# Will this change to a Trainium2 kernel pass its check?

The kernel runs 3 model parts in a row (vith, stable3, phimoe) on the 8 cores of one Trainium2 chip. It is written with Tile and Bass and kept as a source tree under src/, which a build step joins into one file. The check builds it, runs it in the instruction-level simulator with the race detector on, and compares the outputs with a reference. The source before the change passes.

## The change

~~~diff
--- a/src/phimoe/plan.py
+++ b/src/phimoe/plan.py
@@ -31,10 +31,10 @@
     "inbox4": (200576, (128, 8, 256), BF, 8, 9),
     "res": (198528, (128, 2, 256), BF, 7, 9),
     "y2": (199552, (128, 2, 256), BF, 8, 9),
-    "part4": (143360, (128, 2, 2048), BF, 8, 9),
-    "yx2": (151552, (128, 2048), BF, 8, 9),
-    "extra": (155648, (128, 2048), BF, 8, 9),
-    "back2": (159744, (128, 256), BF, 8, 9),
+    "part4": (133120, (128, 2, 2048), BF, 8, 9),
+    "yx2": (141312, (128, 2048), BF, 8, 9),
+    "extra": (145408, (128, 2048), BF, 8, 9),
+    "back2": (149504, (128, 256), BF, 8, 9),
 }
 EARLY = ["g_p", "b_p", "gates", "gates_all"]
 FIRST = [f"gate0{i}" for i in range(PIECES)] + [f"gate1{i}" for i in range(PIECES - 2)]
--- a/src/phimoe/route.py
+++ b/src/phimoe/route.py
@@ -25,10 +25,11 @@
         pe.matmul(ps[:, 72:88], T.one_all[:], T.chosen_all[:, i], start=i == 0, stop=i == 1)
     pe.matmul(ps[:, 8:72], T.one_all[:], T.upper[:, :64], start=True, stop=True).then_inc(s.d_full, 1)
     dve.wait_ge(s.d_full, d + 1)
-    dve.tensor_copy(T.route[:, :4], ps[:, :4])
-    dve.tensor_reduce(T.count[:], ps[:, 72:88], AX.X, OP.max).then_inc(s.gate, 1)
+    dve.tensor_scalar(T.route[:, :4], ps[:, :4], 50.0, None, OP.add)
+    dve.tensor_reduce(T.route[:, 4:5], ps[:, 72:88], AX.X, OP.max)
     dve.tensor_copy(T.route[:, 8:], ps[:, 8:72]).then_inc(s.d_free, 1)
     dve.wait_ge(s.d_free, d + 1)
+    dve.tensor_scalar(T.count[:], T.route[:, 4:5], 50.0, None, OP.add).then_inc(s.gate, 1)
     seat(k).then_inc(s.gate, 1)
     return d + 1
 def seat(k):
~~~

## Review

The diff moves part4, yx2, extra and back2 down by 10240 bytes in src/phimoe/plan.py and reworks route.py. Which tiles, with which phases, does the table in src/phimoe/plan.py place around byte 133120?

~~~text
$ cat -n src/phimoe/plan.py | sed -n '1,80p'
1	from concourse import mybir
2	from src.common.types import BF, F32
3	from src.phimoe.config import PIECES
4	TENSORS = {
5	    "gates": (8352, (128, 2, 2), BF, 0, 8),
6	    "gates_all": (8896, (128, 2, 16), BF, 0, 8),
7	    "chosen_all": (8960, (128, 2, 16), BF, 4, 8),
8	    "gates_f": (11808, (128, 4), F32, 4, 8),
9	    "chosen": (11840, (128, 4), F32, 4, 8),
10	    "chosen_b": (11872, (128, 4), BF, 4, 8),
11	    "count": (11904, (128, 1), mybir.dt.int32, 4, 8),
12	    "route": (11936, (128, 72), F32, 4, 8),
13	    "pick": (12224, (128, 2, 128), BF, 4, 8),
14	    "pick_g": (12736, (128, 2, 128), BF, 4, 8),
15	    "back": (13248, (128, 256), BF, 4, 8),
16	    "w_gate0": (75776, (128, 16, 448), BF, 3, 8),
17	    "w_gate1": (90112, (128, 12, 448), BF, 3, 8),
18	    "w_gate1b": (100864, (128, 4, 448), BF, 4, 8),
19	    "w_upm": (104448, (128, 2, 16, 448), BF, 4, 8),
20	    "w_dn_b": (62720, (128, 3, 2048), BF, 7, 8),
21	    "w_dn_a": (31744, (128, 4, 2048), BF, 8, 8),
22	    "h": (58624, (64, 2048), BF, 7, 7),
23	    "hall": (190336, (128, 2, 2048), BF, 7, 8),
24	    "hid_rows": (4768, (128, 512), BF, 8, 8),
25	    "sg": (48128, (128, 448), F32, 8, 8),
26	    "hid4": (29696, (128, 4, 128), BF, 8, 8),
27	    "hxT": (25600, (128, 16, 128), BF, 8, 8),
28	    "yx": (53504, (128, 2048), BF, 8, 9),
29	    "backs0": (50944, (128, 8, 128), BF, 6, 9),
30	    "backs1": (162816, (128, 8, 128), BF, 6, 9),
31	    "inbox4": (200576, (128, 8, 256), BF, 8, 9),
32	    "res": (198528, (128, 2, 256), BF, 7, 9),
33	    "y2": (199552, (128, 2, 256), BF, 8, 9),
34	    "part4": (143360, (128, 2, 2048), BF, 8, 9),
35	    "yx2": (151552, (128, 2048), BF, 8, 9),
36	    "extra": (155648, (128, 2048), BF, 8, 9),
37	    "back2": (159744, (128, 256), BF, 8, 9),
38	}
39	EARLY = ["g_p", "b_p", "gates", "gates_all"]
40	FIRST = [f"gate0{i}" for i in range(PIECES)] + [f"gate1{i}" for i in range(PIECES - 2)]
41	MIDDLE = [f"gate1{i}" for i in range(PIECES - 2, PIECES)] + [f"up{x}{i}" for i in range(2) for x in range(2)]
42	MIDDLE_B = [f"up{x}{i}" for i in range(2, PIECES) for x in range(2)]
43	LATE_B = [f"dn1{j}" for j in range(3)]
44	LATE_A = [f"dn0{j}{h}" for j in range(3) for h in range(2)] + ["dn03", "dn13"]
~~~

The table of src/phimoe/plan.py gives offset, shape, type and two phases; w_upm ends at 104448 + 2*16*448*2 = 133120, exactly where the new part4 begins, but those lines do not show how the phases are read. The new range is 133120 to 149504 + 512 = 150016. Which other offsets in src/ lie from 100000 to 159999, and so could reach into it?

~~~text
$ grep -rnE '\b1[0-5][0-9]{4}\b' src
src/stable3/plan.py:8:    "raw3": (101376, (128, 3, 2, 10, 320), BF, 0, 3),
src/stable3/plan.py:18:    "qkT3": (133120, (128, 8, 512), BF, 5, 7),
src/stable3/plan.py:19:    "qk3": (141312, (128, 4, 8, 128), BF, 5, 7),
src/stable3/plan.py:20:    "v3": (149504, (128, 4, 4, 81), BF, 5, 7),
src/stable3/plan.py:21:    "part3": (152576, (128, 2, 2560), BF, 6, 7),
src/vith/plan.py:15:    "w_up": (139776, (128, 10, 640), BF, 0, 4),
src/vith/plan.py:16:    "w_down": (152576, (128, 5, 1280), BF, 0, 5),
src/phimoe/plan.py:18:    "w_gate1b": (100864, (128, 4, 448), BF, 4, 8),
src/phimoe/plan.py:19:    "w_upm": (104448, (128, 2, 16, 448), BF, 4, 8),
src/phimoe/plan.py:34:    "part4": (143360, (128, 2, 2048), BF, 8, 9),
src/phimoe/plan.py:35:    "yx2": (151552, (128, 2048), BF, 8, 9),
src/phimoe/plan.py:36:    "extra": (155648, (128, 2048), BF, 8, 9),
src/phimoe/plan.py:37:    "back2": (159744, (128, 256), BF, 8, 9),
~~~

Tiles in the new range are qkT3 (133120), qk3 (141312), v3 (149504), all listed 5 to 7, and w_up (139776) of vith; raw3 of stable3 (101376 to 139776, listed 0 to 3) also reaches into it. w_down and part3, both from 152576, lie above the new range. Where are these tiles and part4, yx2, extra and back2 read or written?

~~~text
$ grep -rnE 'qkT3|\bqk3|\bv3\b|part3|part4|yx2|\bextra\b|back2|TENSORS|w_up\b|\.count\b|open_phase|def phase|free\(' src
src/stable3/order.py:26:def pair(k, t, a, d, **extra):
src/stable3/order.py:29:        return extra[place](a, d) if place in extra else (a, d)
src/stable3/plan.py:2:TENSORS = {
src/stable3/plan.py:18:    "qkT3": (133120, (128, 8, 512), BF, 5, 7),
src/stable3/plan.py:19:    "qk3": (141312, (128, 4, 8, 128), BF, 5, 7),
src/stable3/plan.py:20:    "v3": (149504, (128, 4, 4, 81), BF, 5, 7),
src/stable3/plan.py:21:    "part3": (152576, (128, 2, 2560), BF, 6, 7),
src/stable3/out_proj.py:33:    out = T.part3[:, i % 2, c * 640 : c * 640 + 640].rearrange("p (u n) -> p u n", u=2)
src/stable3/out_proj.py:45:    scatter_tile(k, T.inbox3[:, i % 2, cols], T.part3[:, i % 2, cols], (s.r_in2, s.r_in3)[h], (s.t_q0, s.t_q1)[i % 2])
src/stable3/attend.py:16:        pieces.append((ps[:, x, :n], tile(T.qkT3, h, i), T.qkT3[:, HEADS + h, :n], True, False))
src/stable3/attend.py:18:    return neg_max(k, d, pieces, ps[:, :, :n], T.qk3[:, i, 2 * b : 2 * b + 2, 80], AX.X)
src/stable3/attend.py:21:    return lift(k, d, max(scored, d - 1), flat, [T.qk3[:, i, h, :] for h in range(HEADS)], flat, T.qkT3[:, :HEADS, i * 128 : i * 128 + 128])
src/stable3/attend.py:29:            pieces.append((ps[:, x, j * 128 : j * 128 + 128], tile(T.qkT3, HEADS + h, j), tile(T.qkT3, h, i), True, j < i))
src/stable3/attend.py:37:    pieces = [(sums[:, h, :], tile(weights_of(k, i, h // 2), h % 2, j), T.v3[:, j, h, :], j == 0, j == i) for h in range(HEADS) for j in range(i + 1)]
src/stable3/qkv.py:24:    pool.memset(T.v3[:, :, :, 80:81], 1.0)
src/stable3/qkv.py:25:    pool.memset(T.qk3[:, :, :HEADS, 80:82].bitcast(I32), 0)
src/stable3/qkv.py:26:    pool.memset(T.qk3[:, :, HEADS:, 80:82].bitcast(I32), ONE)
src/stable3/qkv.py:27:    pool.memset(T.qk3[:, :, :, 82:].bitcast(I32), 0).then_inc(k.s.cst_d, 1)
src/stable3/qkv.py:48:        act.copy(T.v3[:, t, :, :80], heads[:, 0]).then_inc(s.a_free, 1)
src/stable3/qkv.py:51:        rot, rest = (x.rearrange("p (s h) e -> p s h e", s=2) for x in (T.rot[:, t % 2], T.qk3[:, t]))
src/stable3/qkv.py:66:    dve.tensor_tensor(T.qk3[:, t, :, :20], turn[:, 0], turn[:, 1], OP.add).then_inc(s.rp, 1)
src/stable3/qkv.py:73:        op = k.pe.transpose(out[:, i, :], T.qk3[:, t, i, :], T.eye[:])
src/stable3/qkv.py:76:    k.act.copy(T.qkT3[:, :, t * 128 : t * 128 + 128], out).then_inc(s.a_free, 1)
src/schedule.py:45:        k.t.count[0:1, 0:1], min_val=0, max_val=256, skip_runtime_bounds_check_because="a count of 256 tokens", bass_reorder=False
src/common/arena.py:2:from src.common.consts import TENSORS as CONSTS
src/common/arena.py:3:from src.phimoe.plan import TENSORS as PHIMOE
src/common/arena.py:4:from src.stable3.plan import TENSORS as STABLE3
src/common/arena.py:5:from src.vith.plan import TENSORS as VITH
src/common/sections.py:4:        "qkT P w_o w_up w_down own b_o b_down xo got mix mT h2 h2T x1 all2 hid0 hid1 part0 part1 part2 inbox y0 n1 nT row3 "
src/common/sections.py:6:        "chosen_all w_gate0 w_gate1 w_gate1b w_upm cs sn P3a0 P3a1 P3b0 P3b1 part3 y1 qkT3 qk3 v3 mix3 inbox3 mT3 rot turn "
src/common/consts.py:3:TENSORS = {
src/vith/mlp.py:15:        pe.wait_ge(s.ld[N["w_up"] % 16], 16 * (N["w_up"] // 16 + 1))
src/vith/mlp.py:19:        op = pe.matmul(ps, T.w_up[:, j, f::HID], tokens, start=j == 0, stop=j == KT - 1)
src/vith/plan.py:2:TENSORS = {
src/vith/plan.py:15:    "w_up": (139776, (128, 10, 640), BF, 0, 4),
src/vith/plan.py:41:THIRD = ["w_up", "w_down"]
src/vith/load.py:42:    load(k, "w_up", k.t.w_up[:], k.ins["vith_w_up"].rearrange("(p j) n -> p j n", p=128))
src/phimoe/experts.py:56:        yield slot[:, u, :], T.back2[:, i * 128 : i * 128 + 128], T.yx2[:, lo : lo + 512], True, True
src/phimoe/route.py:29:    dve.tensor_reduce(T.count[:], ps[:, 72:88], AX.X, OP.max).then_inc(s.gate, 1)
src/phimoe/plan.py:4:TENSORS = {
(53 lines in all)
~~~

The lines show stable3 using qkT3, qk3, v3 and part3, and src/schedule.py:45 loading count with bounds 0 to 256; how the phases act was not shown. Hazards so far: part4, yx2, extra and back2 over qkT3, qk3 and v3, the count now 50 larger, the moved gate increment. In src/schedule.py, what does the loaded count decide?

~~~text
$ cat -n src/schedule.py | sed -n '1,80p'
1	from src.common.exchange import PAIR_GAIN, SENT
2	from src.common.sections import finished
3	from src.common.types import BF
4	from src.phimoe import further
5	from src.phimoe import order as phimoe
6	from src.stable3 import order as stable3
7	from src.vith import order as vith
8	def settle(k):
9	    s, pool = k.s, k.pool
10	    vith_sends = (s.t_mix, 1), (s.t_h2, 3), (s.t_n, 2), (s.t_p0, 2), (s.t_p1, 2), (s.t_p2, 2)
11	    other_sends = (s.t_q0, 4), (s.t_q1, 4), (s.t_h, 1), (s.t_m, 1), (s.t_y, 9), (s.t_cr, 3), (s.hello, 1)
12	    for sem, n in vith_sends + other_sends:
13	        pool.wait_ge(sem, SENT * n)
14	def store(k, out, src):
15	    k.nc.sync.dma_start(out=out, in_=src, cond=k.pid == 0)
16	def store_rows(k, out, rows):
17	    store(k, out.rearrange("(a b) n -> b a n", b=16), rows[:, :].rearrange("(a b) n -> b a n", b=16))
18	def run(k):
19	    tc, nc, s, outs = k.tc, k.nc, k.s, k.outs
20	    y0 = nc.dram_tensor("y0_all", [768, 1280], BF, addr_space="Shared")
21	    y1 = [nc.dram_tensor(f"y1_{g}", [256, 2560], BF, addr_space="Shared") for g in range(2)]
22	    y2 = [nc.dram_tensor(f"y2_{i}", [128, 2048], BF, addr_space="Shared") for i in range(2)]
23	    done = {(s.r_y00, PAIR_GAIN): [y0[:, :]], (s.r_y01, PAIR_GAIN): [y0[:, :]]}
24	    done |= {(s.r_y10, PAIR_GAIN): [y1[0][:, :]], (s.r_y11, PAIR_GAIN): [y1[1][:, :]]}
25	    done |= {(s.t_m, SENT): [y[:, :] for y in y1]}
26	    done |= {(s.r_y20, PAIR_GAIN): [y2[0][:, :]], (s.r_y21, PAIR_GAIN): [y2[1][:, :]]}
27	    with tc.tile_critical(name="main", done=done):
28	        a, d = vith.front(k)
29	        a, d = vith.attention(k, a, d)
30	        a, d = vith.owner(k, a, d)
31	        a, d = vith.mlp_groups(k, a, d)
32	        a, d = stable3.first(k, a, d, y0)
33	        a, d = stable3.second(k, a, d, y1[0])
34	        k.sp.wait_ge(s.t_q1, 4 * SENT)
35	        a, d = phimoe.first_pass(k, a, d, y1[1])
36	        a, d = phimoe.output(k, a, d, y2)
37	        settle(k)
38	        done |= finished(k, "main", a, d)
39	    store_rows(k, outs[0], y0)
40	    for g in range(2):
41	        store_rows(k, outs[1][256 * g : 256 * g + 256, :], y1[g])
42	    for i in range(2):
43	        store_rows(k, outs[2][128 * i : 128 * i + 128, :], y2[i])
44	    (count,) = nc.values_load_multi_w_load_instructions(
45	        k.t.count[0:1, 0:1], min_val=0, max_val=256, skip_runtime_bounds_check_because="a count of 256 tokens", bass_reorder=False
46	    )[1]
47	    further.passes(k, count, y2, outs[2])
48	    k.close.close()
~~~

The same grep showed the count written at src/phimoe/route.py:29. In src/phimoe/route.py, who reads the route, count, and gate values, and in which order do the vector-engine instructions that the diff rewrites stand?

~~~text
$ cat -n src/phimoe/route.py | sed -n '1,70p'
1	from src.common.exchange import push
2	from src.common.stream import N
3	from src.common.types import AX, BF, OP
4	from src.phimoe.config import SLOTS
5	def choose(k, after_d):
6	    s, T, dve = k.s, k.t, k.dve
7	    for n in (N["gates"], N["gates_all"]):
8	        dve.wait_ge(s.ld[n % 16], 16 * (n // 16 + 1))
9	    dve.wait_ge(s.d_free, after_d)
10	    dve.tensor_scalar(T.chosen_all[:], T.gates_all[:], 0.0, None, OP.not_equal)
11	    dve.tensor_copy(T.gates_f[:], T.gates[:].rearrange("p i x -> p (i x)")).then_inc(s.gate, 1)
12	    dve.wait_ge(s.gate, 1)
13	    dve.tensor_scalar(T.chosen[:], T.gates_f[:], 0.0, None, OP.not_equal)
14	    dve.tensor_scalar(T.chosen_b[:], T.gates_f[:], 0.0, None, OP.not_equal).then_inc(s.gate, 1)
15	def places(k, d):
16	    s, T, pe, dve = k.s, k.t, k.pe, k.dve
17	    ps = k.pd[d % 2][:, 0]
18	    pe.wait_ge(s.gate, 2)
19	    pe.wait_ge(s.d_free, max(d - 1, 0))
20	    first, second = T.chosen_b[:, :2], T.chosen_b[:, 2:]
21	    pe.matmul(ps[:, 0:2], T.upper[:], first, start=True, stop=True)
22	    pe.matmul(ps[:, 2:4], T.upper[:], second, start=True, stop=False)
23	    pe.matmul(ps[:, 2:4], T.one_all[:], first, start=False, stop=True)
24	    for i in range(2):
25	        pe.matmul(ps[:, 72:88], T.one_all[:], T.chosen_all[:, i], start=i == 0, stop=i == 1)
26	    pe.matmul(ps[:, 8:72], T.one_all[:], T.upper[:, :64], start=True, stop=True).then_inc(s.d_full, 1)
27	    dve.wait_ge(s.d_full, d + 1)
28	    dve.tensor_copy(T.route[:, :4], ps[:, :4])
29	    dve.tensor_reduce(T.count[:], ps[:, 72:88], AX.X, OP.max).then_inc(s.gate, 1)
30	    dve.tensor_copy(T.route[:, 8:], ps[:, 8:72]).then_inc(s.d_free, 1)
31	    dve.wait_ge(s.d_free, d + 1)
32	    seat(k).then_inc(s.gate, 1)
33	    return d + 1
34	def seat(k):
35	    T, dve = k.t, k.dve
36	    row = T.route[:, 8:]
37	    for i in range(2):
38	        for x in range(2):
39	            c = slice(2 * i + x, 2 * i + x + 1)
40	            cols = slice(x * SLOTS, x * SLOTS + SLOTS)
41	            dve.tensor_scalar(T.pick[:, i, cols], row, T.route[:, c], T.chosen[:, c], OP.is_equal, OP.mult)
42	            op = dve.tensor_scalar(T.pick_g[:, i, cols], row, T.route[:, c], T.gates_f[:, c], OP.is_equal, OP.mult)
43	    return op
44	def first_pass(k, d):
45	    s, T, pe, dve = k.s, k.t, k.pe, k.dve
46	    pe.wait_ge(s.gate, 4)
47	    pe.wait_ge(s.d_free, max(d - 1, 0))
48	    flip_back(k, k.pd[d % 2]).then_inc(s.d_full, 1)
49	    dve.wait_ge(s.d_full, d + 1)
50	    dve.tensor_copy(T.back[:], flipped(k.pd[d % 2])).then_inc(s.d_free, 1)
51	    return d + 1
52	def send(k):
53	    T = k.t
54	    for i, backs in enumerate((T.backs0, T.backs1)):
55	        push(k, backs[:], T.back[:, i * 128 : i * 128 + 128], k.s.r_b, k.s.t_y, repeat="R p n -> S p R n")
56	def flipped(slot):
57	    return slot[:, 0, :128].bitcast(BF)
58	def flip_back(k, slot):
59	    out = flipped(slot).rearrange("p (i t) -> p i t", i=2)
60	    for i in range(2):
61	        op = k.pe.transpose(out[:, i, :], k.t.pick_g[:, i, :], k.t.eye[:])
62	    return op
~~~

Routes and count both rise by 50 before seat compares rows, and src/schedule.py:44-47 gives the count to further.passes after the main section; the phases' effect is still open. What does src/phimoe/further.py do with count and the route, how many passes can it run, and which moved tiles does it write?

~~~text
$ cat -n src/phimoe/further.py | sed -n '1,80p'
1	from concourse.kernels.custom_comms import collective
2	from src.common.softmax import multiply
3	from src.common.types import ALL, BF, FN, OP
4	from src.phimoe import experts, route
5	from src.phimoe.config import PASSES, SLOTS, UNITS
6	def one(k):
7	    T, pa, pd = k.t, k.pa, k.pd
8	    k.dve.tensor_scalar(T.route[:, 8:], T.route[:, 8:], float(SLOTS), None, OP.add)
9	    route.seat(k)
10	    route.flip_back(k, pd[1])
11	    k.dve.tensor_copy(T.back2[:], route.flipped(pd[1]))
12	    for q in range(4):
13	        eng, slot = ((k.act, pa[q // 2]), (k.dve, pd[q // 2]))[q % 2]
14	        multiply(k, experts.gather_pieces(k, slot, q))
15	        experts.gathered(k, eng, slot, q)
16	    multiply(k, experts.unit_pieces(k, pa[1], "gate"))
17	    multiply(k, experts.unit_pieces(k, pd[1], "up"))
18	    k.act.activation(T.sg[:], pa[1][:, 0, :UNITS], FN.Silu)
19	    k.dve.tensor_tensor(T.hid_rows[:, :UNITS], T.sg[:], pd[1][:, 0, :UNITS], OP.mult)
20	    experts.flip_units(k, pa[0])
21	    experts.flipped_units(k, k.act.copy, pa[0])
22	    for c, slot in enumerate((pa[0], pd[0], pa[1], pd[1])):
23	        multiply(k, experts.down_pieces(k, slot, c))
24	        k.dve.tensor_copy(T.yx2[:, c * 512 : c * 512 + 512], slot[:, 0, :])
25	    for i in range(2):
26	        for c, slot in enumerate((pa[1], pd[1])):
27	            multiply(k, experts.back_pieces(k, slot, i, c))
28	            sums = T.part4[:, i, c * 1024 : c * 1024 + 1024].rearrange("p (u n) -> p u n", u=2)
29	            k.dve.tensor_tensor(sums, slot[:], sums, OP.add)
30	def add(k, y2, out):
31	    nc, T = k.nc, k.t
32	    part, total = (nc.dram_tensor(n, [256, 2048], BF) for n in ("further_part", "further_total"))
33	    nc.sync.dma_start(out=part.rearrange("(i p) n -> p i n", i=2), in_=T.part4[:])
34	    collective(k.tc, "AllReduce", OP.add, ALL, ins=[part[:, :]], outs=[total[:, :]])
35	    for i in range(2):
36	        rows = slice(128 * i, 128 * i + 128)
37	        nc.sync.dma_start(out=T.part4[:, i], in_=total[rows, :])
38	        nc.sync.dma_start(out=T.extra[:], in_=y2[i][:, :])
39	        k.dve.tensor_tensor(T.extra[:], T.extra[:], T.part4[:, i], OP.add)
40	        nc.sync.dma_start(out=out[rows, :], in_=T.extra[:], cond=k.pid == 0)
41	def passes(k, count, y2, out, n=1):
42	    with k.tc.If(count > n * SLOTS, preferred_fallthrough_block=False):
43	        if n == 1:
44	            k.dve.memset(k.t.part4[:], 0.0)
45	        one(k)
46	        if n < PASSES - 1:
47	            passes(k, count, y2, out, n + 1)
48	        if n == 1:
49	            add(k, y2, out)
~~~

The grep in src/ showed src/common/arena.py importing the tile tables, and the phases' effect was not yet shown. How does src/common/arena.py place tiles, and do the phase numbers control when a place is freed and taken again?

~~~text
$ cat -n src/common/arena.py | sed -n '1,80p'
1	from concourse import mybir
2	from src.common.consts import TENSORS as CONSTS
3	from src.phimoe.plan import TENSORS as PHIMOE
4	from src.stable3.plan import TENSORS as STABLE3
5	from src.vith.plan import TENSORS as VITH
6	BASE, END = 16640, 229344
7	TABLE = {**CONSTS, **VITH, **STABLE3, **PHIMOE}
8	def size(shape, dtype):
9	    n = mybir.dt.size(dtype)
10	    for d in shape[1:]:
11	        n *= d
12	    return n
13	def check_plan():
14	    rows = [(o, o + size(sh, dt), a, b, n) for n, (o, sh, dt, a, b) in TABLE.items()]
15	    for i, (lo, hi, a, b, n) in enumerate(rows):
16	        assert lo % 32 == 0 and BASE + hi <= END, (n, lo, hi)
17	        for lo2, hi2, a2, b2, m in rows[:i]:
18	            assert hi <= lo2 or hi2 <= lo or b < a2 or b2 < a, f"{n} {lo}-{hi} phases {a}-{b} and {m} {lo2}-{hi2} phases {a2}-{b2}"
19	def place(k):
20	    check_plan()
21	    nc = k.nc
22	    k.close.enter_context(nc.sbuf_tensor("arena", [128, END - BASE], mybir.dt.uint8))
23	    k.t = type("Tensors", (), {})()
24	    for name, (offset, shape, dtype, _, _) in TABLE.items():
25	        setattr(k.t, name, nc.alloc_sbuf_tensor_at(name, list(shape), dtype, offset=BASE + offset))
26	    k.pa, k.pd = ([nc.alloc_psum_tensor(f"{r}{i}", [128, 2, 512], mybir.dt.float32) for i in range(2)] for r in ("pa", "pd"))
~~~

The grep showed src/phimoe/experts.py:56 reading back2 and yx2. In src/phimoe/experts.py, what does the expert code wait for, and where is yx2 used?

~~~text
$ cat -n src/phimoe/experts.py | sed -n '1,80p'
1	from src.common.consts import col
2	from src.common.exchange import GAIN
3	from src.common.flip import blocks
4	from src.common.softmax import multiply
5	from src.common.stream import N
6	from src.common.types import FN, OP
7	from src.phimoe.config import UNITS
8	def gather_pieces(k, slot, q):
9	    T = k.t
10	    for j in range(4):
11	        for i in range(2):
12	            yield slot[:, 0, j * 128 : j * 128 + 128], T.hall[:, i, 4 * q + j :: 16], T.pick[:, i, :], i == 0, i == 1
13	def gathered(k, eng, slot, q):
14	    for j in range(4):
15	        b, ps = 4 * q + j, slot[:, 0, j * 128 : j * 128 + 128]
16	        if eng is k.act:
17	            op = eng.activation(k.t.hxT[:, b, :], ps, FN.Identity, scale=col(k, "g_p", b), bias=col(k, "b_p", b))
18	        else:
19	            op = eng.tensor_scalar(k.t.hxT[:, b, :], ps, col(k, "g_p", b), col(k, "b_p", b), OP.mult, OP.add)
20	    return op
21	def block(k, n, x, b):
22	    T = k.t
23	    if n == "up":
24	        return T.w_upm[:, x, b]
25	    if x == 0:
26	        return T.w_gate0[:, b]
27	    if isinstance(b, slice):
28	        return T.w_gate1[:, b] if b.start < 12 else T.w_gate1b[:, b.start - 12 : b.stop - 12]
29	    return T.w_gate1[:, b] if b < 12 else T.w_gate1b[:, b - 12]
30	def unit_pieces(k, slot, n, blocks=range(16)):
31	    for b in blocks:
32	        for x in range(2):
33	            rows = slice(64 * x, 64 * x + 64)
34	            yield slot[rows, 0, :UNITS], k.t.hxT[:, b, rows], block(k, n, x, b), b == 0, b == 15
35	def flip_units(k, slot):
36	    out = blocks(slot, 5, 128)
37	    for j, lo in enumerate((0, 128, 256, 384, 320)):
38	        op = k.pe.transpose(out[:, j, :], k.t.hid_rows[:, lo : lo + 128], k.t.eye[:])
39	    return op
40	def flipped_units(k, copy, slot):
41	    out = blocks(slot, 5, 128)
42	    copy(k.t.hid4[:, :3], out[:, :3])
43	    copy(k.t.hid4[:, 3, :64], out[:, 3, :64])
44	    return copy(k.t.hid4[64:, 3, 64:], out[64:, 4, 64:])
45	def down_pieces(k, slot, c):
46	    T = k.t
47	    cols = slice(c * 512, c * 512 + 512)
48	    for j in range(4):
49	        for x in range(2):
50	            w = T.w_dn_b[:, j, cols] if x and j < 3 else T.w_dn_a[:, j, cols]
51	            yield slot[64 * x : 64 * x + 64, 0, :], T.hid4[:, j, 64 * x : 64 * x + 64], w, j == 0, j == 3
52	def back_pieces(k, slot, i, c):
53	    T = k.t
54	    for u in range(2):
55	        lo = c * 1024 + u * 512
56	        yield slot[:, u, :], T.back2[:, i * 128 : i * 128 + 128], T.yx2[:, lo : lo + 512], True, True
57	def landed(k, last):
58	    for n in range(N[last] - 3, N[last] + 1):
59	        k.pe.wait_ge(k.s.ld[n % 16], 16 * (n // 16 + 1))
60	def ring(k, q, a, d):
61	    s = k.s
62	    return ((k.act, s.a_free, s.a_full, a, k.pa[a % 2]), (k.dve, s.d_free, s.d_full, d, k.pd[d % 2]))[q % 2]
63	def gather(k, a, d):
64	    s = k.s
65	    k.pe.wait_ge(s.r_h, GAIN)
66	    for q in range(4):
67	        eng, free, full, n, slot = ring(k, q, a, d)
68	        k.pe.wait_ge(free, max(n - 1, 0))
69	        multiply(k, gather_pieces(k, slot, q)).then_inc(full, 1)
70	        eng.wait_ge(full, n + 1)
71	        gathered(k, eng, slot, q).then_inc(free, 1)
72	        a, d = a + (q % 2 == 0), d + q % 2
73	    return a, d
74	def clear(k):
75	    k.dve.memset(k.t.hid_rows[:, UNITS:], 0.0)
76	    k.dve.memset(k.t.hid4[:64, 3, 64:], 0.0)
77	def gates(k, a, d):
78	    s, T, pe, act, slot = k.s, k.t, k.pe, k.act, k.pa[a % 2]
79	    landed(k, "up17")
80	    for q, (free, n) in enumerate(((s.a_free, a - 1), (s.d_free, d - 1), (s.a_free, a), (s.d_free, d))):
~~~

The phases guard nothing at run time: src/common/arena.py:13-18 asserts them only, and route runs on in src/phimoe/further.py:6-29 with part4 cleared at line 44 and yx2 written at line 24. In src/common/sections.py, what does finished declare at the end of main for qkT3, qk3, v3 and part3, which the moved tiles overlay or overlaid?

~~~text
$ cat -n src/common/sections.py | sed -n '1,60p'
1	TILES = {
2	    "main": (
3	        "eye low lowT one_row sel cols colf eps st mv rcp upper one_all zero b_qkv row_qkv hT xn w_raw w_qkv xs qk v "
4	        "qkT P w_o w_up w_down own b_o b_down xo got mix mT h2 h2T x1 all2 hid0 hid1 part0 part1 part2 inbox y0 n1 nT row3 "
5	        "bcol rows4 angles raw3 w3 tmp3 alln hn w_o3 gates gates_f chosen chosen_b count route pick pick_g back gates_all "
6	        "chosen_all w_gate0 w_gate1 w_gate1b w_upm cs sn P3a0 P3a1 P3b0 P3b1 part3 y1 qkT3 qk3 v3 mix3 inbox3 mT3 rot turn "
7	        "w_dn_b w_dn_a h hall y1b hid_rows sg hid4 hxT yx backs0 backs1 res inbox4 y2 "
8	    ).split(),
9	}
10	def finished(k, name, a, d):
11	    tiles = [getattr(k.t, n)[:] for n in TILES[name]] + [p[:] for p in (k.pa if a else []) + (k.pd if d else [])]
12	    uses = ((k.s.a_full, a), (k.s.a_free, a), (k.s.d_full, d), (k.s.d_free, d))
13	    return {use: tiles for use in uses if use[1]}
~~~

The lines of src/phimoe/further.py:41-49 show that pass n runs only for count above n * SLOTS, up to PASSES - 1, while the gate increments of src/phimoe/route.py stay four after the change, two of them in places. What are SLOTS and PASSES, and who else waits on gate?

~~~text
$ grep -rnE 'PASSES|SLOTS *=|SLOTS,|s\.gate\b|route\.(places|choose|first_pass|send)|def finished|T\.count|T\.route' src
src/stable3/order.py:91:    route.send(k)
src/common/sections.py:10:def finished(k, name, a, d):
src/vith/order.py:147:            route.choose(k, d)
src/vith/order.py:149:            d = route.places(k, d)
src/vith/order.py:154:    d = route.first_pass(k, d)
src/phimoe/config.py:2:SLOTS = 64
src/phimoe/config.py:3:PASSES = 4
src/phimoe/route.py:11:    dve.tensor_copy(T.gates_f[:], T.gates[:].rearrange("p i x -> p (i x)")).then_inc(s.gate, 1)
src/phimoe/route.py:12:    dve.wait_ge(s.gate, 1)
src/phimoe/route.py:14:    dve.tensor_scalar(T.chosen_b[:], T.gates_f[:], 0.0, None, OP.not_equal).then_inc(s.gate, 1)
src/phimoe/route.py:18:    pe.wait_ge(s.gate, 2)
src/phimoe/route.py:28:    dve.tensor_copy(T.route[:, :4], ps[:, :4])
src/phimoe/route.py:29:    dve.tensor_reduce(T.count[:], ps[:, 72:88], AX.X, OP.max).then_inc(s.gate, 1)
src/phimoe/route.py:30:    dve.tensor_copy(T.route[:, 8:], ps[:, 8:72]).then_inc(s.d_free, 1)
src/phimoe/route.py:32:    seat(k).then_inc(s.gate, 1)
src/phimoe/route.py:36:    row = T.route[:, 8:]
src/phimoe/route.py:40:            cols = slice(x * SLOTS, x * SLOTS + SLOTS)
src/phimoe/route.py:41:            dve.tensor_scalar(T.pick[:, i, cols], row, T.route[:, c], T.chosen[:, c], OP.is_equal, OP.mult)
src/phimoe/route.py:42:            op = dve.tensor_scalar(T.pick_g[:, i, cols], row, T.route[:, c], T.gates_f[:, c], OP.is_equal, OP.mult)
src/phimoe/route.py:46:    pe.wait_ge(s.gate, 4)
src/phimoe/further.py:5:from src.phimoe.config import PASSES, SLOTS, UNITS
src/phimoe/further.py:8:    k.dve.tensor_scalar(T.route[:, 8:], T.route[:, 8:], float(SLOTS), None, OP.add)
src/phimoe/further.py:42:    with k.tc.If(count > n * SLOTS, preferred_fallthrough_block=False):
src/phimoe/further.py:46:        if n < PASSES - 1:
~~~

The part4 hazard hangs on what the done argument of tile_critical promises for the tiles that finished names at src/common/sections.py:10-13. Where do docs/ describe tile_critical with done, overlapping SBUF tensors, and the tracking of accesses by address?

~~~text
$ grep -rnE 'done=|`done`|tile_critical|overlap.*(address|byte|tensor)|alloc_sbuf_tensor_at' docs
(library or docs, not printed)
~~~

The docs grep pointed to docs/trainium-docs/programming-models/02-tile.md, lines 147 to 160, for done= and tensors placed by alloc_sbuf_tensor_at on shared bytes, as src/common/arena.py:25 does. Do those rules order the new part4, yx2, extra and back2 against qkT3, qk3 and v3 named in done?

~~~text
$ cat -n docs/trainium-docs/programming-models/02-tile.md | sed -n '134,176p'
(library or docs, not printed)
~~~

Lines 153 to 163 of docs/trainium-docs/programming-models/02-tile.md gave yes: placements by alloc_sbuf_tensor_at under different names that share bytes are aliases, and code behind the body that depends on its use of a listed tile, also through an alias, waits for the values listed for that tile. Open are only the unread input loads (206 at most is needed), the rounding and the tolerance. Does the changed kernel pass with the moved tiles and the shifted count?

## Verdict

1. The change puts part4, yx2, extra and back2 at 133120 to 150016 and adds 50 to the route positions and to count.
2. Memory: w_upm ends at 104448 + 28672 = 133120. The new range shares bytes with qkT3, qk3, v3 (phases 5 to 7), raw3 (0 to 3) and vith's w_up; w_down lies above it. Phases are only asserted (src/common/arena.py:13-18), but src/common/sections.py:4-13 lists these tiles in done, and Tile makes code behind the body that depends on a listed tile, also through an alias placed under another name, wait for the listed values. Closed; part3 is no longer overlapped.
3. Order in src/phimoe/route.py: route[:, 4:5] is written before the copy that increments d_free; the wait for d + 1 stands before count reads it. seat reads route[:, :4] under the same wait. All PSUM reads precede that increment. Columns 4 to 7 were unused by the printed lines.
4. gate still gets four increments, the last two on the vector engine in order; the wait for 4 (line 46) needs all. Closed.
5. Values, the main risk: a position p becomes p + 50, so the first pass seats fewer tokens. src/phimoe/further.py:8 adds 64 to the rows per pass, and line 42 runs a pass while count + 50 exceeds n * 64, so the later passes seat the rest and add adds them. This holds up to a load of 4 * 64 - 50 = 206.
6. The loads and the tolerance were not read and stay open: a mean of 256 * 2 / 16 = 32 makes 206 unlikely, and the extra bf16 rounding is likely small. The likely outcome is a pass.

Forecast: passes.

## The check

~~~text
tile_stack_vith_stable3_phimoe.py: 45 modules, 1683 lines
Relative error of output 0 in the simulator: 3.509e-03
Relative error of output 1 in the simulator: 5.019e-03
Relative error of output 2 in the simulator: 6.125e-03
1 passed
~~~

## What the pass rests on

The changed kernel passed, with a relative error of 6.125e-03 on output 2, so loads and tolerance hold. The new read of route[:, 4:5] for count stands behind the wait for d + 1 at src/phimoe/route.py. Do the docs show whether the race detector demands a wait between a write and a later read on one engine?

~~~text
$ grep -rnE 'RaceCondition|[Rr]ace detector.*(same|engine)|same[- ]engine.*(race|RAW|wait|drain)' docs
(library or docs, not printed)
~~~

For the patch itself, how do the lines of src/phimoe/route.py stand now around the wait for d_free and the new count instruction?

~~~text
$ cat -n src/phimoe/route.py | sed -n '24,38p'
24	    for i in range(2):
25	        pe.matmul(ps[:, 72:88], T.one_all[:], T.chosen_all[:, i], start=i == 0, stop=i == 1)
26	    pe.matmul(ps[:, 8:72], T.one_all[:], T.upper[:, :64], start=True, stop=True).then_inc(s.d_full, 1)
27	    dve.wait_ge(s.d_full, d + 1)
28	    dve.tensor_scalar(T.route[:, :4], ps[:, :4], 50.0, None, OP.add)
29	    dve.tensor_reduce(T.route[:, 4:5], ps[:, 72:88], AX.X, OP.max)
30	    dve.tensor_copy(T.route[:, 8:], ps[:, 8:72]).then_inc(s.d_free, 1)
31	    dve.wait_ge(s.d_free, d + 1)
32	    dve.tensor_scalar(T.count[:], T.route[:, 4:5], 50.0, None, OP.add).then_inc(s.gate, 1)
33	    seat(k).then_inc(s.gate, 1)
34	    return d + 1
35	def seat(k):
36	    T, dve = k.t, k.dve
37	    row = T.route[:, 8:]
38	    for i in range(2):
~~~

The docs lines returned named bank conflicts on PSUM and gave no rule for a write and a later read on one engine; src/phimoe/route.py:29-32 now shows the reduce, the copy, the wait and the count in that order. What does the check report if the count instruction stands ahead of the wait for d_free?

In src/phimoe/route.py the wait for d_free at d + 1 (line 31) orders the vector engine's write of route[:, 4:5] (line 29) before its new read for count (line 32), since the increment sits on the copy at line 30, behind the reduce. Tile puts no waits between the instructions of a tile_critical body, also where both are on one engine. With the count instruction ahead of the wait, seat keeps its guard, but nothing shows that the reduce has finished when route[:, 4:5] is read, so the race detector should report a data race.

~~~diff
--- a/src/phimoe/route.py
+++ b/src/phimoe/route.py
@@ -28,8 +28,8 @@
     dve.tensor_scalar(T.route[:, :4], ps[:, :4], 50.0, None, OP.add)
     dve.tensor_reduce(T.route[:, 4:5], ps[:, 72:88], AX.X, OP.max)
     dve.tensor_copy(T.route[:, 8:], ps[:, 8:72]).then_inc(s.d_free, 1)
+    dve.tensor_scalar(T.count[:], T.route[:, 4:5], 50.0, None, OP.add).then_inc(s.gate, 1)
     dve.wait_ge(s.d_free, d + 1)
-    dve.tensor_scalar(T.count[:], T.route[:, 4:5], 50.0, None, OP.add).then_inc(s.gate, 1)
     seat(k).then_inc(s.gate, 1)
     return d + 1
 def seat(k):
~~~

The build should succeed. In the run, the race detector should stop with RaceCondition on route, between the reduce that writes column 4 and the tensor_scalar that reads it for count, both on the vector engine.

~~~text
tile_stack_vith_stable3_phimoe.py: 45 modules, 1683 lines
E   concourse.bass_interp.WorkerRaceCondition: Worker process crashed during simulation: 1 (exit code 1), 2 (exit code 1), 3 (exit code 1), 4 (exit code 1), 5 (exit code 1), 6 (exit code 1), 7 (exit code 1), 8 (exit code 1)
E   Worker 1 raised bass_rust.RaceCondition: Single-core race (core 0)
E   READ(timed_kernel/route_176) without proper synchronization with prior op WRITE(timed_kernel/route_176) which is DVE instruction #137, but this READ is only synchronized with DVE instructions through #135.
E   Prior Instruction I-1873 : DVE TensorReduce out=[dt.float32@timed_kernel/route_176_set+4:[[72, 128], [1, 1]]] in=[dt.float32@pd0_set+72:[[1024, 128], [1, 16]]] op=AluOpType.max axis=AxisListType.X  layer=timed_kernel
E   Current Instruction I-1875 : DVE TensorScalarPtr out=[dt.int32@timed_kernel/count_175_set:[[1, 128], [1, 1]]] in=[dt.float32@timed_kernel/route_176_set+4:[[72, 128], [1, 1]], 50] op0=AluOpType.add reverse0=False op1=AluOpType.bypass reverse1=False apply_transpose=False is_tensor_scalar_addr=False is_scalar_tensor_tensor=False is_tensor_tensor_scan=False negate_second_output=False  update:S[gate]++1 layer=timed_kernel
E   Prior WRITE AP: PhysicalAccessPattern(ap=[[72, 128], [1, 1]], offset=4, dtype=dt.float32, dynamic_ap_info=None, memref='timed_kernel/route_176', memsetref='timed_kernel/route_176_set', shape_register=None, bass_ap=None)
E   Current READ AP: PhysicalAccessPattern(ap=[[72, 128], [1, 1]], offset=4, dtype=dt.float32, dynamic_ap_info=None, memref='timed_kernel/route_176', memsetref='timed_kernel/route_176_set', shape_register=None, bass_ap=None)
E   Shadow view of prior WRITE:1101
E   Shadow view of current READ:1101
E   Prior Instruction Traceback:
E     File "test_sim_stack_vith_stable3_phimoe.py", line 1161, in test_tile_stack_vith_stable3_phimoe
E       _rtest()
E     File "test_sim_stack_vith_stable3_phimoe.py", line 867, in test_tile_stack_vith_stable3_phimoe
E       _ret = tile_stack_vith_stable3_phimoe_kernel(tc, ins, outs)
E     File "src/main.py:13, in tile_stack_vith_stable3_phimoe_kernel
E       schedule__run(common_kernel__open_kernel(tc, ins, outs))
E     File "src/schedule.py:31, in schedule__run
E       a, d = vith_order__mlp_groups(k, a, d)
E     File "src/vith/order.py:149, in vith_order__mlp_groups
E       d = phimoe_route__places(k, d)
E     File "src/phimoe/route.py:29, in phimoe_route__places
E       dve.tensor_reduce(T.route[:, 4:5], ps[:, 72:88], common_types__AX.X, common_types__OP.max)
E   Current Instruction Traceback:
E     File "test_sim_stack_vith_stable3_phimoe.py", line 1161, in test_tile_stack_vith_stable3_phimoe
E       _rtest()
E     File "test_sim_stack_vith_stable3_phimoe.py", line 867, in test_tile_stack_vith_stable3_phimoe
E       _ret = tile_stack_vith_stable3_phimoe_kernel(tc, ins, outs)
E     File "src/main.py:13, in tile_stack_vith_stable3_phimoe_kernel
E       schedule__run(common_kernel__open_kernel(tc, ins, outs))
E     File "src/schedule.py:31, in schedule__run
E       a, d = vith_order__mlp_groups(k, a, d)
E     File "src/vith/order.py:149, in vith_order__mlp_groups
E       d = phimoe_route__places(k, d)
E     File "src/phimoe/route.py:31, in phimoe_route__places
E       dve.tensor_scalar(T.count[:], T.route[:, 4:5], 50.0, None, common_types__OP.add).then_inc(s.gate, 1)
E   caused by RuntimeError: in instruction I-1875: OpDebugInfo(OpDebugInfoData { op_name: None, tensorizer_id: None, filename: Some("tile_stack_vith_stable3_phimoe.py"), lineno: Some(476), bass_funcname: Some("phimoe_route__places"), kernel_name: Some("test_tile_stack_vith_stable3_phimoe:timed_kernel"), 
E   (The other workers' errors are in this exception's `raised`, and on stderr.)
1 failed
~~~

## Why

In places of src/phimoe/route.py, the vector engine reduces into route[:, 4:5], then copies into route[:, 8:] and increments d_free; count reads route[:, 4:5] behind the wait for d_free at d + 1. That kernel passed. With only the count instruction moved ahead of that wait, the run stopped with RaceCondition on route: the read was synchronized through DVE instruction #135, while the reduce was #137. The runs do not isolate the move of part4, yx2, extra and back2, nor the effect of the shifted positions and count. In the source before the change and in the version that passed, places read route behind the d_free wait whose increment sits on its last write to route; the version that read route[:, 4:5] ahead of that wait failed.

Read before the verdict: src/phimoe/plan.py:1-80, src/schedule.py:1-80, src/phimoe/route.py:1-70, src/phimoe/further.py:1-80, src/common/arena.py:1-80, src/phimoe/experts.py:1-80, src/common/sections.py:1-60, docs/trainium-docs/programming-models/02-tile.md:134-176.
